# Will this change to a Trainium2 kernel pass its check?

The kernel runs 3 model parts in a row (stable3, qwenmoe, mobilellm) on the 8 cores of one Trainium2 chip. It is written with Tile and Bass and kept as a source tree under src/, which a build step joins into one file. The check builds it, runs it in the instruction-level simulator with the race detector on, and compares the outputs with a reference. The source before the change passes.

## The change

~~~diff
--- a/src/common/arena.py
+++ b/src/common/arena.py
@@ -5,8 +5,8 @@
     "tab32": ([128, WIDTH], F32), "tab16": ([128, WIDTH], BF16), "place": ([128, 4, 96], BF16), "minus_half": ([128, 12], F32),
     "stat": ([128, 64], F32), "x_all": ([96, 2560], BF16), "vec_in": ([10, 512], BF16), "rows": ([4, 864], BF16), "gates_in": ([96, 3], BF16), "vec1f": ([128, 2, 20], F32),
     "hid1": ([128, 7, 96], BF16), "y0": ([128, 512], BF16), "gain2": ([128, 512], BF16), "gates": ([128, 3, 96], F32),
-    "hid2": ([128, 12, 96], BF16), "part_a": ([96, 1152], BF16), "part_o": ([96, 1408], BF16),
-    "got_a": ([96, 1152], BF16), "got_o": ([96, 1408], BF16), "y1a": ([96, 384], BF16), "y1b": ([64, 448], BF16), "y0r": ([32, 512], BF16),
+    "hid2": ([128, 12, 96], BF16), "part2": ([96, 2048], BF16), "part_o": ([96, 512], BF16),
+    "got2": ([96, 2048], BF16), "got_o": ([96, 512], BF16), "y1a": ([96, 384], BF16), "y1b": ([64, 448], BF16), "y0r": ([32, 512], BF16),
     "xt": ([128, 2, 48], BF16), "xg": ([128, 2, 48], BF16), "sq3": ([128, 2, 48], F32), "ga": ([128, 2], F32), "turn": ([128, 128], BF16),
     "gm": ([128, 2], F32), "qk": ([128, 384], BF16), "v_new": ([32, 384], BF16), "qt": ([128, 3, 4, 6], BF16),
     "p": ([108, 193], F32), "pb": ([108, 193], BF16), "pt": ([96, 2, 108], BF16), "dg": ([108, 108], BF16), "pn": ([6, 108], BF16),
--- a/src/common/exchange.py
+++ b/src/common/exchange.py
@@ -3,8 +3,9 @@
 from concourse.replica_groups import get_cc_xor_peer_info
 from src.common.kit import CORES, F32
 LANDINGS = {
-    "y0 parts": ("got1",), "h2": ("ht2",), "y0 rows": ("out0",), "y1 parts": ("gotf",), "qkv parts": ("gq",), "mix": ("mt_all",),
-    "h4": ("h4a", "h4b", "ss_all"), "mlp parts": ("got4",), "row parts": ("got_a", "got_o"), "y2 rows": ("out2",), "rest rows": ("out0r", "out1"),
+    "y0 parts": ("got1",), "h2": ("ht2",), "y1 parts": ("gotf",), "qkv parts": ("gq",), "y1 row parts": ("got2",), "mix": ("mt_all",),
+    "rows": ("out0", "out1"), "h4": ("h4a", "h4b", "ss_all"), "rest parts": ("got_o",), "mlp parts": ("got4",), "rest rows": ("out0r",),
+    "y2 rows": ("out2",),
 }
 class Exchange:
     def __init__(self, kit):
@@ -22,17 +23,16 @@
         return self
     def broadcast(self, dst, src, **pattern):
         return self.cc.remote_dma_broadcast_einops(dst, src, remote_sem=self.came, **pattern)
-    def expect(self, count):
-        self.cc.wait_inc(self.came, count, acquire=[t[:] for t in self.tensors])
-    def rows_to_owners(self, *pairs):
+    def expect(self, count, hold=False):
+        self.cc.wait_inc(self.came, count, acquire=[t[:] for t in self.tensors], block_collective=hold)
+    def rows_to_owners(self, dst, src):
         n = 0
-        for dst, src in pairs:
-            for half in range(2):
-                rows = slice(48 * half, 48 * half + 48)
-                n += self.broadcast(dst[rows, :], src[rows, :], rearrange="R (S t) n -> S (R t) n", sizes={"t": 6})
+        for half in range(2):
+            rows = slice(48 * half, 48 * half + 48)
+            n += self.broadcast(dst[rows, :], src[rows, :], rearrange="R (S t) n -> S (R t) n", sizes={"t": 6})
         self.expect(n)
-    def features_to_owners(self, dst, src, width):
-        self.expect(self.broadcast(dst[:], src[0:48, :], rearrange="R q (S n) -> S q R n", sizes={"n": width}))
+    def features_to_owners(self, dst, src, width, hold=False):
+        self.expect(self.broadcast(dst[:], src[0:48, 0:CORES * width], rearrange="R q (S n) -> S q R n", sizes={"n": width}), hold)
     def sequences_to_owners(self, dst, src):
         self.expect(self.broadcast(dst[:].bitcast(F32), src[:].bitcast(F32), rearrange="R (S t) n -> S (R t) n", sizes={"t": 6}))
     def slots_to_all(self, dst, src):
@@ -49,10 +49,12 @@
             peer = get_cc_xor_peer_info(arm.logical, rank, node_id_4=arm.node_id_4)
             to = {"rid": peer.peer_routing_id, "pnc": peer.peer_pid, "write_sem": self.came.sem}
             moves = [([bass.Src(src)], [bass.Dst(place(rank), **to)]) for place, src in pieces]
-            self.cc.remote_dma_fused([bass.RemoteDMATransfer(pieces=moves, dma_engine_mask=peer.peer_dma_mask)])
+            engines = [e for e in range(16) if peer.peer_dma_mask >> e & 1]
+            hands = [moves[i::len(engines)] for i in range(min(len(engines), len(moves)))]
+            self.cc.remote_dma_fused([bass.RemoteDMATransfer(pieces=hand, dma_engine_mask=1 << e) for e, hand in zip(engines, hands)])
             if rank == 0:
                 come = [get_cc_xor_peer_info(arm.logical + r, r, node_id_4=arm.node_id_4).peer_dma_mask for r in range(CORES)]
-                self.expect(sum(bin(m).count("1") for m in come))
+                self.expect(sum(min(bin(m).count("1"), len(moves)) for m in come))
 def row_pieces(out, src, blocks, width, first=0):
     def place(half, n):
         return lambda r: out[48 * half + 6 * r:48 * half + 6 * r + 6, first + width * n:first + width * n + width]
--- a/src/common/outputs.py
+++ b/src/common/outputs.py
@@ -1,22 +1,14 @@
 from src.common.lines import section
-BANKS = {"y1a": 5, "y1b": 6, "y0r": 7}
-ROWS = {"y1a": (3, 384, "got_a", 0), "y0r": (1, 512, "got_o", 0), "y1b": (2, 448, "got_o", 512)}
-def rows(kit):
-    nc, mem, pe, dve, act = kit.nc, kit.mem, kit.lines["pe"], kit.lines["dve"], kit.lines["act"]
-    with section(kit, "rows") as sec:
-        for n, (name, (blocks, width, got, first)) in enumerate(ROWS.items()):
-            ps = mem.bank[BANKS[name]]
-            for c in range(blocks):
-                at = first + width * c
-                mm = nc.tensor.matmul(ps[32 * c:32 * c + 32, 0:width], lhsT=kit.c16["fold12"][:96, :], rhs=mem[got][:, at:at + width],
-                                      start=True, stop=True, tile_position=(0, 32 * c))
-            folded = pe.inc(mm)
-            eng, line, copy = ((nc.vector, dve, nc.vector.tensor_copy), (nc.scalar, act, nc.scalar.copy))[n % 2]
-            pe.wait(eng, folded)
-            line.inc(copy(out=mem[name][:], in_=ps[:32 * blocks, 0:width]))
-        for line in (dve, act):
-            for name in (*ROWS, "got_a", "got_o", "tab16"):
-                sec.ends(line, line.total, mem[name])
-            for b in BANKS.values():
-                sec.ends(line, line.total, mem.bank[b])
+def rows(kit, name, got, first, blocks, width, bank):
+    nc, mem, pe, dve = kit.nc, kit.mem, kit.lines["pe"], kit.lines["dve"]
+    with section(kit, f"rows_{name}") as sec:
+        ps = mem.bank[bank]
+        for n in range(blocks):
+            at = first + width * n
+            mm = nc.tensor.matmul(ps[32 * n:32 * n + 32, 0:width], lhsT=kit.c16["fold12"][:96, :], rhs=mem[got][:, at:at + width],
+                                  start=True, stop=True, tile_position=(0, 32 * n))
+        pe.wait(nc.vector, pe.inc(mm))
+        done = dve.inc(nc.vector.tensor_copy(out=mem[name][:], in_=ps[:32 * blocks, 0:width]))
+        for t in (mem[name], mem[got], mem["tab16"], ps):
+            sec.ends(dve, done, t)
 
--- a/src/common/stream.py
+++ b/src/common/stream.py
@@ -11,12 +11,16 @@
     tensor: object = None
     ready: int = 0
     line: object = None
+    rank: int = 0
     after: int = -1
     dmas: list = field(default_factory=list)
 class Stream:
-    def __init__(self, kit, loads):
+    def __init__(self, kit, loads, late):
         self.kit, self.loads, self.issued, self.released = kit, loads, 0, 0
         self.by_name = {ld.name: ld for ld in loads}
+        self.order = [ld for ld in loads if ld.name not in late] + [self.by_name[n] for n in late]
+        for i, ld in enumerate(self.order):
+            ld.rank = i
         self.lines = [Line(kit.tc, f"load{i}") for i in range(SEMS)]
         for line in self.lines:
             kit.lines[line.name] = line
@@ -29,8 +33,10 @@
             if at + n > RING:
                 at = 0
             ld.tensor = self.kit.mem.put(f"w{i}", ld.shape, BF16, self.kit.mem.ring_at + at)
-            over = [k for k, (a, b) in enumerate(spans) if a < at + n and at < b]
-            ld.after = max([i - SEMS] + over)
+            over = [self.loads[k].rank for k, (a, b) in enumerate(spans) if a < at + n and at < b]
+            if i >= SEMS:
+                over.append(self.loads[i - SEMS].rank)
+            ld.after = max(over, default=-1)
             spans.append((at, at + n))
             at += n
             ld.line, ld.dmas = self.lines[i % SEMS], ld.pieces(ld.tensor)
@@ -56,16 +62,17 @@
         ld.line.wait(engine, ld.ready)
         return ld.tensor
     def free(self, inst, name):
-        assert self.loads[self.released].name == name, (name, self.loads[self.released].name)
+        assert self.order[self.released].name == name, (name, self.order[self.released].name)
         self.released += 1
         self.freed.inc(inst)
     def count_of(self, name):
-        return self.loads.index(self.by_name[name]) + 1
+        return self.by_name[name].rank + 1
     def begin(self):
         self.first = self.released, self.issued
     def ends(self, sec):
         for i in range(self.first[0], self.released):
-            sec.ends(self.freed, i + 1, self.loads[i].tensor)
-        for ld in self.loads[max(self.released, self.first[1]):self.issued]:
-            sec.ends(ld.line, ld.ready, ld.tensor)
+            sec.ends(self.freed, i + 1, self.order[i].tensor)
+        for ld in self.loads[self.first[1]:self.issued]:
+            if ld.rank >= self.released:
+                sec.ends(ld.line, ld.ready, ld.tensor)
 
--- a/src/mobilellm/mlp.py
+++ b/src/mobilellm/mlp.py
@@ -13,7 +13,7 @@
     rstd = pool.inc(nc.gpsimd.tensor_tensor(out=st[:48, 51:52], in0=st[:48, 50:51], in1=mem["minus_half"][:48, 0:1], op=ALU.pow))
     pool.wait(nc.vector, rstd)
     return dve.inc(nc.vector.tensor_scalar(out=mem["rdiag"][:], in0=kit.c32["ident"][:48, 0:48], scalar1=st[:48, 51:52], scalar2=None, op0=ALU.mult))
-def run(kit):
+def run(kit, upto):
     nc, mem, stream = kit.nc, kit.mem, kit.stream
     pe, act, dve, freed = (kit.lines[n] for n in ("pe", "act", "dve", "freed"))
     r3 = mem["r4"][:].rearrange("p (o t) -> p o t", o=1).broadcast_to([128, HID, 48])
@@ -26,6 +26,8 @@
                     h = mem["h4a"][:, k, :] if k < 8 else mem["h4b"][:]
                     mm = nc.tensor.matmul(mem.bank[b][:, 48 * m:48 * m + 48], lhsT=w[:, k, 128 * m:128 * m + 128], rhs=h,
                                           start=k == 0, stop=k == TILES - 1)
+                    if m == k == 0 and name == "gate":
+                        stream.issue(upto, hold=(pe, pe.inc(mm)))
             stream.free(mm, f"mo_{name}")
             if name == "gate":
                 dve.wait(nc.tensor, diag)
--- a/src/qwenmoe/config.py
+++ b/src/qwenmoe/config.py
@@ -24,13 +24,13 @@
     return out
 def loads_down(ins, part, cols):
     first, end = cols[0][0], cols[-1][0] + cols[-1][1]
-    cut = {"a": 640, "b": 512}[part]
+    cuts = {"a": ((0, end - first),), "b": ((0, 512), (512, end - first))}[part]
     out = []
     for e in range(EXPERTS):
         w = matrix(ins, "down", e)[:, first:end]
         main, tail = w[0:256].rearrange("(k p) n -> p k n", p=128), w[256:352]
         def pieces(t, main=main, tail=tail):
-            return [(dst[..., a:b], src[..., a:b]) for a, b in ((0, cut), (cut, end - first)) for dst, src in ((t[:, 0:2, :], main), (t[:96, 2, :], tail))]
+            return [(dst[..., a:b], src[..., a:b]) for a, b in cuts for dst, src in ((t[:, 0:2, :], main), (t[:96, 2, :], tail))]
         out.append(Load(f"qw_down_{part}{e}", [128, 3, end - first], pieces))
     return out
 
--- a/src/qwenmoe/experts.py
+++ b/src/qwenmoe/experts.py
@@ -3,7 +3,6 @@
 def matmuls(kit, e, free):
     nc, mem, stream = kit.nc, kit.mem, kit.stream
     ht = mem["ht2"][:].rearrange("p r (k u t) -> p k u r t", k=16, u=2)
-    began = None
     for name, bank in (("gate", GATE[e % 2]), ("up", UP[e % 2])):
         for line, count in free:
             line.wait(nc.tensor, count)
@@ -17,10 +16,8 @@
                         mm = nc.tensor.matmul(mem.bank[bank][:rows, 96 * m:96 * m + 96], lhsT=w[:, c % STEP, at:at + rows],
                                               rhs=ht[:, J * c + j], start=c == 0 and j == 0 and m == 0,
                                               stop=c == CHUNKS - 1 and j == J - 1, skip_group_check=True)
-                        began = began or kit.lines["pe"].inc(mm)
             stream.free(mm, load)
         free = []
-    return began
 def hidden(kit, e, silu_read, tmp_read):
     nc, mem = kit.nc, kit.mem
     act, dve, freed = kit.lines["act"], kit.lines["dve"], kit.lines["freed"]
--- a/src/qwenmoe/layer.py
+++ b/src/qwenmoe/layer.py
@@ -7,20 +7,19 @@
     with section(kit, "qwenmoe") as sec:
         for name in ("sparse", "kt"):
             sec.ends(lines["pool"], lines["pool"].inc(nc.gpsimd.memset(mem[name][:], 0.0)), mem[name])
+        kit.stream.issue(upto)
         down.seed(kit, DOWN_A, A)
         read, hid = [(0, lines["dve"].entry)] * 2, [lines["dve"].entry]
         for e in range(EXPERTS):
-            began = experts.matmuls(kit, e, [] if e < 2 else [(lines["act"], read[e][0]), (lines["dve"], read[e][1])])
-            if e == 0:
-                kit.stream.issue(upto, hold=(lines["pe"], began))
+            experts.matmuls(kit, e, [] if e < 2 else [(lines["act"], read[e][0]), (lines["dve"], read[e][1])])
             silu, done, shown = experts.hidden(kit, e, read[e][1], hid[e])
             read.append((silu, done))
             hid.append(shown)
         done = down.matmuls(kit, "a", DOWN_A, A, hid[1:])
-        counts = down.store(kit, "a", DOWN_A, A, done, mem["part_a"], 0)
-        warm(kit, 7, 6)
+        counts = down.store(kit, "a", DOWN_A, A, done, mem["part2"], 0)
+        warm(kit, 7, 2)
         for line, count in counts.items():
-            for name in ("ht2", "silu2", "tmp2", "hid2", "gates", "part_a", "place", "y0"):
+            for name in ("ht2", "silu2", "tmp2", "hid2", "gates", "part2", "place", "y0"):
                 sec.ends(line, count, mem[name])
             for b in range(7):
                 sec.ends(line, count, mem.bank[b])
@@ -39,9 +38,9 @@
     mem = kit.mem
     with section(kit, "qw_rest_end") as sec:
         done = down.matmuls(kit, "b", DOWN_B, B, experts=(2, 3))
-        counts = down.store(kit, "b", DOWN_B, B, done, mem["part_o"], 512)
+        counts = down.store(kit, "b", DOWN_B, B, done, mem["part2"], 1152)
         for line, count in counts.items():
-            for name in ("hid2", "part_o"):
+            for name in ("hid2", "part2"):
                 sec.ends(line, count, mem[name])
             for b in DOWN_B:
                 sec.ends(line, count, mem.bank[b])
--- a/src/schedule.py
+++ b/src/schedule.py
@@ -17,50 +17,54 @@
 def loads(ins):
     b = qwenmoe_config.loads_down(ins, "b", qwenmoe_config.B)
     return (stable3_config.loads(ins) + qwenmoe_config.loads_in(ins) + qwenmoe_config.loads_down(ins, "a", qwenmoe_config.A)
-            + mobilellm_config.loads_project(ins) + mobilellm_config.loads_past(ins, "k") + mobilellm_config.loads_past(ins, "v")
-            + b[:2] + mobilellm_config.loads_out(ins) + b[2:] + stable3_rest.loads(ins) + mobilellm_config.loads_mlp(ins))
+            + b[:2] + mobilellm_config.loads_project(ins) + mobilellm_config.loads_past(ins, "k") + b[2:]
+            + mobilellm_config.loads_past(ins, "v") + stable3_rest.loads(ins) + mobilellm_config.loads_out(ins) + mobilellm_config.loads_mlp(ins))
+LATE = []
 def run(tc, ins, outs):
     kit = Kit(tc, ins, outs)
     mem = kit.mem = Arena(kit.nc)
     kit.lines = {name: Line(tc, name) for name in ("xin", "tab", "vin", "small", "place", "pe", "act", "dve", "pool")}
     with mem.stack, tc.manual_schedule(engines={EngineType.Pool, EngineType.SP}), Exchange(kit) as x:
-        kit.stream = Stream(kit, loads(ins))
+        kit.stream = Stream(kit, loads(ins), LATE)
         consts.embed(kit)
         first_layer(kit, mem, x)
         second_layer(kit, mem, x)
         third_layer(kit, mem, x)
 def first_layer(kit, mem, x):
-    stable3.run(kit, "qw_up11")
-    x.at("y0 parts").rows_to_owners((mem["got1"], mem["part1"]))
+    stable3.run(kit, "qw_up31")
+    x.at("y0 parts").rows_to_owners(mem["got1"], mem["part1"])
 def second_layer(kit, mem, x):
     vectors.spread(kit)
     head.run(kit)
     x.at("h2").slots_to_all(mem["ht2"], mem["h2t"])
     qwenmoe.run(kit, "mo_k")
-    x.at("y1 parts").features_to_owners(mem["gotf"], mem["part_a"], MINE)
+    x.at("y1 parts").features_to_owners(mem["gotf"], mem["part2"], MINE)
+    qwenmoe.rest_begin(kit)
 def third_layer(kit, mem, x):
     nc, outs = kit.nc, kit.outs
-    project.run(kit, "qw_down_b1")
+    project.run(kit, "mo_v")
     x.at("qkv parts").sequences_to_owners(mem["gq"], mem["pq"])
-    x.at("y0 rows").to_rank0(row_pieces(mem["out0"], mem["y0"], 4, 512))
     keys.run(kit)
+    qwenmoe.rest_end(kit)
     attend.run(kit, "mo_gate")
+    x.at("y1 row parts").rows_to_owners(mem["got2"], mem["part2"])
     x.at("mix").slots_to_all(mem["mt_all"], mem["mt"])
-    qwenmoe.rest_begin(kit)
+    stable3_rest.run(kit)
+    out.run(kit, "mo_up")
+    x.at("h4").mine_to_all(mem["h4a"], mem["h4b"], mem["pay"], mem["ss_row"], mem["ss_all"])
+    outputs.rows(kit, "y1a", "got2", 0, 3, 384, 5)
+    outputs.rows(kit, "y1b", "got2", 1152, 2, 448, 6)
+    mlp.run(kit, "mo_down")
+    x.at("rest parts").rows_to_owners(mem["got_o"], mem["part_o"])
+    x.at("rows").to_rank0(row_pieces(mem["out0"], mem["y0"], 4, 512) + row_pieces(mem["out1"], mem["y1a"], 3, 384)
+                          + row_pieces(mem["out1"], mem["y1b"], 2, 448, 1152))
     nc.sync.dma_start(out=outs[0][:, 0:2048], in_=mem["out0"][:])
-    out.run(kit, "mo_down")
-    x.at("h4").mine_to_all(mem["h4a"], mem["h4b"], mem["pay"], mem["ss_row"], mem["ss_all"])
-    qwenmoe.rest_end(kit)
-    stable3_rest.run(kit)
-    x.at("row parts").rows_to_owners((mem["got_a"], mem["part_a"]), (mem["got_o"], mem["part_o"]))
-    mlp.run(kit)
+    nc.sync.dma_start(out=outs[1][:, :], in_=mem["out1"][:])
     x.at("mlp parts").features_to_owners(mem["got4"], mem["part4"], MINE)
-    outputs.rows(kit)
-    x.at("rest rows").to_rank0(row_pieces(mem["out1"], mem["y1a"], 3, 384) + row_pieces(mem["out1"], mem["y1b"], 2, 448, 1152)
-                               + row_pieces(mem["out0r"], mem["y0r"], 1, 512))
+    outputs.rows(kit, "y0r", "got_o", 0, 1, 512, 6)
+    x.at("rest rows").to_rank0(row_pieces(mem["out0r"], mem["y0r"], 1, 512))
     finish.run(kit)
     x.at("y2 rows").to_rank0([(lambda r: mem["out2"][:, MINE * r:MINE * r + MINE], mem["y2"][:])])
-    nc.sync.dma_start(out=outs[1][:, :], in_=mem["out1"][:])
     nc.sync.dma_start(out=outs[0][:, 2048:], in_=mem["out0r"][:])
     nc.sync.dma_start(out=outs[2][:, :], in_=mem["out2"][:])
 
--- a/src/stable3/config.py
+++ b/src/stable3/config.py
@@ -18,7 +18,7 @@
     wd = ins["stable3_w_down"]
     for d in range(3):
         src = wd[256 * d:256 * d + 256, 0:MAIN].rearrange("(k p) n -> p k n", p=128)
-        out.append(Load(f"st_down{d}", [128, PER_LOAD, MAIN], lambda t, src=src: [(t[..., a:a + 1024], src[..., a:a + 1024]) for a in (0, 1024)]))
-    out.append(Load("st_down3", [96, 1, MAIN], lambda t: [(t[:, 0, a:a + 1024], wd[768:864, a:a + 1024]) for a in (0, 1024)]))
+        out.append(Load(f"st_down{d}", [128, PER_LOAD, MAIN], lambda t, src=src: [(t[:], src)]))
+    out.append(Load("st_down3", [96, 1, MAIN], lambda t: [(t[:, 0, :], wd[768:864, 0:MAIN])]))
     return out
 
--- a/src/stable3/rest.py
+++ b/src/stable3/rest.py
@@ -17,7 +17,7 @@
             mm = nc.tensor.matmul(ps, lhsT=mem["hid1"][:HID[i], i, :], rhs=w[:HID[i], i, :], start=False, stop=i == 6)
         stream.free(mm, "st_rest")
         freed.wait(nc.vector, stream.count_of("st_rest"))
-        done = dve.inc(nc.vector.tensor_copy(out=mem["part_o"][:, 0:512], in_=ps))
+        done = dve.inc(nc.vector.tensor_copy(out=mem["part_o"][:], in_=ps))
         for name in ("x_all", "hid1", "tab16", "part_o"):
             sec.ends(dve, done, mem[name])
         sec.ends(dve, done, mem.bank[BANK])
~~~

## Review

The diff reorders the loads in src/schedule.py and reworks in src/common/stream.py which release a load waits for. The question here is how a load gets its ring bytes, which earlier releases it waits for, and which queue issues it.

~~~text
$ cat -n src/common/stream.py | sed -n '1,75p'
1	from dataclasses import dataclass, field
2	from src.common.arena import RING, size_of
3	from src.common.kit import BF16
4	from src.common.lines import Line
5	SEMS = 16
6	@dataclass
7	class Load:
8	    name: str
9	    shape: list
10	    pieces: object
11	    tensor: object = None
12	    ready: int = 0
13	    line: object = None
14	    after: int = -1
15	    dmas: list = field(default_factory=list)
16	class Stream:
17	    def __init__(self, kit, loads):
18	        self.kit, self.loads, self.issued, self.released = kit, loads, 0, 0
19	        self.by_name = {ld.name: ld for ld in loads}
20	        self.lines = [Line(kit.tc, f"load{i}") for i in range(SEMS)]
21	        for line in self.lines:
22	            kit.lines[line.name] = line
23	        self.freed = kit.lines["freed"] = Line(kit.tc, "freed")
24	        self.plan()
25	    def plan(self):
26	        at, spans, counts = 0, [], [0] * SEMS
27	        for i, ld in enumerate(self.loads):
28	            n = size_of(ld.shape, BF16)
29	            if at + n > RING:
30	                at = 0
31	            ld.tensor = self.kit.mem.put(f"w{i}", ld.shape, BF16, self.kit.mem.ring_at + at)
32	            over = [k for k, (a, b) in enumerate(spans) if a < at + n and at < b]
33	            ld.after = max([i - SEMS] + over)
34	            spans.append((at, at + n))
35	            at += n
36	            ld.line, ld.dmas = self.lines[i % SEMS], ld.pieces(ld.tensor)
37	            counts[i % SEMS] += 16 * len(ld.dmas)
38	            ld.ready = counts[i % SEMS]
39	        for i in range(1, len(self.loads)):
40	            self.loads[i].after = max(self.loads[i].after, self.loads[i - 1].after)
41	    def issue(self, upto, hold=None):
42	        sync = self.kit.nc.sync
43	        if hold:
44	            hold[0].wait(sync, hold[1])
45	        last = self.loads.index(self.by_name[upto])
46	        while self.issued <= last:
47	            ld = self.loads[self.issued]
48	            if ld.after >= 0:
49	                self.freed.wait(sync, ld.after + 1)
50	            for dst, src in ld.dmas:
51	                count = ld.line.inc(sync.dma_start(out=dst, in_=src), 16)
52	            assert count == ld.ready
53	            self.issued += 1
54	    def wait(self, engine, name):
55	        ld = self.by_name[name]
56	        ld.line.wait(engine, ld.ready)
57	        return ld.tensor
58	    def free(self, inst, name):
59	        assert self.loads[self.released].name == name, (name, self.loads[self.released].name)
60	        self.released += 1
61	        self.freed.inc(inst)
62	    def count_of(self, name):
63	        return self.loads.index(self.by_name[name]) + 1
64	    def begin(self):
65	        self.first = self.released, self.issued
66	    def ends(self, sec):
67	        for i in range(self.first[0], self.released):
68	            sec.ends(self.freed, i + 1, self.loads[i].tensor)
69	        for ld in self.loads[max(self.released, self.first[1]):self.issued]:
70	            sec.ends(ld.line, ld.ready, ld.tensor)
~~~

A load gets ring bytes in list order (lines 27-35) and SP waits freed to after+1 (48-49), so list order and sizes decide. The diff replaces part_a and got_a by part2 and got2 and resizes part_o and got_o in src/common/arena.py; which addresses and ring size apply there?

~~~text
$ cat -n src/common/arena.py | sed -n '1,75p'
1	from contextlib import ExitStack
2	from src.common.consts import WIDTH
3	from src.common.kit import BF16, F32
4	FIXED = {
5	    "tab32": ([128, WIDTH], F32), "tab16": ([128, WIDTH], BF16), "place": ([128, 4, 96], BF16), "minus_half": ([128, 12], F32),
6	    "stat": ([128, 64], F32), "x_all": ([96, 2560], BF16), "vec_in": ([10, 512], BF16), "rows": ([4, 864], BF16), "gates_in": ([96, 3], BF16), "vec1f": ([128, 2, 20], F32),
7	    "hid1": ([128, 7, 96], BF16), "y0": ([128, 512], BF16), "gain2": ([128, 512], BF16), "gates": ([128, 3, 96], F32),
8	    "hid2": ([128, 12, 96], BF16), "part_a": ([96, 1152], BF16), "part_o": ([96, 1408], BF16),
9	    "got_a": ([96, 1152], BF16), "got_o": ([96, 1408], BF16), "y1a": ([96, 384], BF16), "y1b": ([64, 448], BF16), "y0r": ([32, 512], BF16),
10	    "xt": ([128, 2, 48], BF16), "xg": ([128, 2, 48], BF16), "sq3": ([128, 2, 48], F32), "ga": ([128, 2], F32), "turn": ([128, 128], BF16),
11	    "gm": ([128, 2], F32), "qk": ([128, 384], BF16), "v_new": ([32, 384], BF16), "qt": ([128, 3, 4, 6], BF16),
12	    "p": ([108, 193], F32), "pb": ([108, 193], BF16), "pt": ([96, 2, 108], BF16), "dg": ([108, 108], BF16), "pn": ([6, 108], BF16),
13	    "mt": ([128, 9, 6], BF16), "mt_all": ([128, 8, 54], BF16), "x2": ([128, 2, 48], F32), "sq4": ([128, 2, 48], F32), "pay": ([128, 2, 48], BF16),
14	    "ss_row": ([1, 48], F32), "ss_all": ([8, 48], F32), "h4a": ([128, 8, 48], BF16), "h4b": ([128, 48], BF16), "rdiag": ([48, 48], F32),
15	    "r4": ([128, 48], F32), "gate4": ([128, 144], F32), "up4": ([128, 144], F32), "silu4": ([128, 144], F32), "hid4": ([128, 3, 48], BF16),
16	    "part4": ([48, 1152], BF16), "got4": ([48, 8, 144], BF16), "y2": ([48, 144], BF16), "out2": ([48, 1152], BF16),
17	    "got1": ([96, 2048], BF16), "ht2": ([128, 8, 192], BF16), "gotf": ([48, 8, 144], BF16), "gq": ([48, 1922], BF16),
18	    "out0": ([96, 2048], BF16), "out0r": ([96, 512], BF16), "out1": ([96, 2048], BF16),
19	}
20	ZONES = {
21	    "low": {
22	        "z1": (0, [96, 2560], BF16), "ht1": (5120, [128, 20, 96], BF16), "silu1": (8960, [128, 672], F32), "part1": (11648, [96, 2048], BF16),
23	        "kt": (0, [128, 18, 194], BF16), "sparse": (7008, [128, 18 * 134], BF16), "pq": (11840, [48, 1922], BF16), 
24	    },
25	    "high": {
26	        "h2": (0, [128, 512], BF16), "h2t": (1024, [128, 16, 12], BF16), "turn_parts": (1408, [128, 2, 128], F32), "sq2": (2432, [128, 512], F32),
27	        "place32": (4480, [128, 4, 96], F32),
28	        "silu2": (0, [128, 2, 288], F32), "tmp2": (2304, [128, 288], F32),
29	    },
30	}
31	RING = 112 * 1024
32	def size_of(shape, dtype):
33	    n = 4 if dtype == F32 else 2
34	    for d in shape[1:]:
35	        n *= d
36	    return -(-n // 32) * 32
37	class Arena:
38	    def __init__(self, nc):
39	        self.nc, self.stack, self.t = nc, ExitStack(), {}
40	        self.start = -(-nc.sbuf_base // 32) * 32
41	        at = 0
42	        for name, (shape, dtype) in FIXED.items():
43	            self.put(name, shape, dtype, at)
44	            at += size_of(shape, dtype)
45	        for uses in ZONES.values():
46	            for name, (offset, shape, dtype) in uses.items():
47	                self.put(name, shape, dtype, at + offset)
48	            at += max(offset + size_of(shape, dtype) for offset, shape, dtype in uses.values())
49	        self.ring_at = at
50	        self.total = at + RING
51	        self.fence = self.stack.enter_context(nc.sbuf_tensor("arena", [128, self.total // 2], BF16))
52	        self.bank = [self.stack.enter_context(nc.psum_tensor(f"bank{i}", [128, 512], F32)) for i in range(8)]
53	    def put(self, name, shape, dtype, at):
54	        self.t[name] = self.nc.alloc_sbuf_tensor_at(name, shape, dtype, offset=self.start + at)
55	        return self.t[name]
56	    def __getitem__(self, name):
57	        return self.t[name]
~~~

Arena lines 8-9 and the diff both give the parts 2560 columns, so fixed offsets after them stay; the ring holds 112 KiB per partition. Open hazards: landing counts and arrival semaphores in the rewritten to_rank0, SP blocking, ring reuse. Which semaphores, queues and waits does src/common/exchange.py use?

~~~text
$ cat -n src/common/exchange.py | sed -n '1,64p'
1	import concourse.bass as bass
2	from concourse.engine_type import EngineType
3	from concourse.replica_groups import get_cc_xor_peer_info
4	from src.common.kit import CORES, F32
5	LANDINGS = {
6	    "y0 parts": ("got1",), "h2": ("ht2",), "y0 rows": ("out0",), "y1 parts": ("gotf",), "qkv parts": ("gq",), "mix": ("mt_all",),
7	    "h4": ("h4a", "h4b", "ss_all"), "mlp parts": ("got4",), "row parts": ("got_a", "got_o"), "y2 rows": ("out2",), "rest rows": ("out0r", "out1"),
8	}
9	class Exchange:
10	    def __init__(self, kit):
11	        self.kit, self.mem = kit, kit.mem
12	        names = dict.fromkeys(t for ts in LANDINGS.values() for t in ts)
13	        self.opened = kit.tc.collective(replica_groups=[list(range(CORES))], shared_outs=[kit.mem[t][:] for t in names], sems=len(LANDINGS))
14	    def __enter__(self):
15	        self.cc = self.opened.__enter__()
16	        self.sem = dict(zip(LANDINGS, self.cc.sems))
17	        return self
18	    def __exit__(self, *what):
19	        return self.opened.__exit__(*what)
20	    def at(self, name):
21	        self.came, self.tensors = self.sem[name], [self.mem[t] for t in LANDINGS[name]]
22	        return self
23	    def broadcast(self, dst, src, **pattern):
24	        return self.cc.remote_dma_broadcast_einops(dst, src, remote_sem=self.came, **pattern)
25	    def expect(self, count):
26	        self.cc.wait_inc(self.came, count, acquire=[t[:] for t in self.tensors])
27	    def rows_to_owners(self, *pairs):
28	        n = 0
29	        for dst, src in pairs:
30	            for half in range(2):
31	                rows = slice(48 * half, 48 * half + 48)
32	                n += self.broadcast(dst[rows, :], src[rows, :], rearrange="R (S t) n -> S (R t) n", sizes={"t": 6})
33	        self.expect(n)
34	    def features_to_owners(self, dst, src, width):
35	        self.expect(self.broadcast(dst[:], src[0:48, :], rearrange="R q (S n) -> S q R n", sizes={"n": width}))
36	    def sequences_to_owners(self, dst, src):
37	        self.expect(self.broadcast(dst[:].bitcast(F32), src[:].bitcast(F32), rearrange="R (S t) n -> S (R t) n", sizes={"t": 6}))
38	    def slots_to_all(self, dst, src):
39	        flat = src[:] if len(src.shape) == 2 else src[:].rearrange("p k t -> p (k t)")
40	        self.expect(self.broadcast(dst[:], flat, repeat="R p f -> S p R f"))
41	    def mine_to_all(self, slots, stack, pay, row, rows):
42	        n = self.broadcast(slots[:], pay[:, 0, :], repeat="R p f -> S p R f")
43	        n += self.broadcast(stack[:], pay[:16, 1, :], repeat="R q f -> S (R q) f")
44	        n += self.broadcast(rows[:], row[:], repeat="R o f -> S (R o) f")
45	        self.expect(n)
46	    def to_rank0(self, pieces):
47	        for arm in self.kit.tc.SwitchCoreId([EngineType.Pool], n=128):
48	            rank = arm.logical % CORES
49	            peer = get_cc_xor_peer_info(arm.logical, rank, node_id_4=arm.node_id_4)
50	            to = {"rid": peer.peer_routing_id, "pnc": peer.peer_pid, "write_sem": self.came.sem}
51	            moves = [([bass.Src(src)], [bass.Dst(place(rank), **to)]) for place, src in pieces]
52	            self.cc.remote_dma_fused([bass.RemoteDMATransfer(pieces=moves, dma_engine_mask=peer.peer_dma_mask)])
53	            if rank == 0:
54	                come = [get_cc_xor_peer_info(arm.logical + r, r, node_id_4=arm.node_id_4).peer_dma_mask for r in range(CORES)]
55	                self.expect(sum(bin(m).count("1") for m in come))
56	def row_pieces(out, src, blocks, width, first=0):
57	    def place(half, n):
58	        return lambda r: out[48 * half + 6 * r:48 * half + 6 * r + 6, first + width * n:first + width * n + width]
59	    return [(place(half, n), src[32 * n + 6 * half:32 * n + 6 * half + 6, 0:width]) for n in range(blocks) for half in range(2)]
~~~

Each landing name has its own semaphore (line 16), which closes shared counts between exchanges; whether wait_inc holds up Pool was not shown. The diff moves rest_begin and rest_end around project.run and keys.run; which PSUM banks do project.run and keys.run take?

~~~text
$ grep -rnE 'bank\[|BANK|DOWN_[AB]|^[A-Z_0-9, ]+ = |warm\(|\.seed\(|SCORE|B = ' src/mobilellm
src/mobilellm/config.py:2:D, MINE = 1152, 144
src/mobilellm/config.py:3:SEQ, GROUPS, HEADS, E = 6, 6, 3, 64
src/mobilellm/config.py:4:PAIRS = SEQ * GROUPS // 2
src/mobilellm/config.py:5:PITCH = 134
src/mobilellm/config.py:6:KEYS = 193
src/mobilellm/config.py:7:NEW = 96
src/mobilellm/config.py:8:TILES = 9
src/mobilellm/config.py:9:HID = 3
src/mobilellm/config.py:10:ROWS_MINE = [(0, 128), (128, 16)]
src/mobilellm/config.py:11:PROJECT = (0, 1, 2, 3, 4)
src/mobilellm/config.py:12:XT, SQ, SPARE = 7, 6, 5
src/mobilellm/config.py:13:KEY_FLIP = (5, 6)
src/mobilellm/mlp.py:5:GATE, UP, SUM, SCALE, DOWN = 0, 1, 2, 3, (4, 7, 2)
src/mobilellm/mlp.py:9:    total = pe.inc(nc.tensor.matmul(mem.bank[SUM][:48, 0:1], lhsT=mem["ss_all"][:], rhs=kit.c32["ones"][:8, 0:1], start=True, stop=True))
src/mobilellm/mlp.py:11:    var = dve.inc(nc.vector.tensor_scalar(out=st[:48, 50:51], in0=mem.bank[SUM][:48, 0:1], scalar1=1.0 / D, scalar2=1e-6, op0=ALU.mult, op1=ALU.add))
src/mobilellm/mlp.py:27:                    mm = nc.tensor.matmul(mem.bank[b][:, 48 * m:48 * m + 48], lhsT=w[:, k, 128 * m:128 * m + 128], rhs=h,
src/mobilellm/mlp.py:32:                spread = pe.inc(nc.tensor.matmul(mem.bank[SCALE][:, 0:48], lhsT=kit.c32["ones"][:48, :], rhs=mem["rdiag"][:], start=True, stop=True))
src/mobilellm/mlp.py:34:        dve.wait(nc.vector, dve.inc(nc.vector.tensor_copy(out=mem["r4"][:], in_=mem.bank[SCALE][:, 0:48])))
src/mobilellm/mlp.py:39:            scaled.append(dve.inc(nc.vector.tensor_tensor(out=out, in0=mem.bank[b][:, 0:144].rearrange("p (m t) -> p m t", m=HID), in1=r3, op=ALU.mult)))
src/mobilellm/mlp.py:45:        warm(kit, SPARE, 4)
src/mobilellm/mlp.py:51:                mm = nc.tensor.matmul(mem.bank[b][:48, 0:384], lhsT=mem["hid4"][:, m, :], rhs=w[:, m, 384 * c:384 * c + 384], start=m == 0, stop=m == HID - 1)
src/mobilellm/mlp.py:60:            line.inc(copy(out=mem["part4"][:, 384 * c:384 * c + 384], in_=mem.bank[DOWN[c]][:48, 0:384]))
src/mobilellm/mlp.py:65:                sec.ends(line, line.total, mem.bank[b])
src/mobilellm/project.py:12:                mm = nc.tensor.matmul(mem.bank[XT][:rows, 64 * i:64 * i + 48], lhsT=got[:, r, first:first + rows], rhs=kit.c16["ident"][:48, 0:48],
src/mobilellm/project.py:18:            copied = nc.vector.tensor_copy(out=xt[:rows, i, :], in_=mem.bank[XT][:rows, 64 * i:64 * i + 48])
src/mobilellm/project.py:26:        warm(kit, SPARE, 3)
src/mobilellm/project.py:34:                    mm = nc.tensor.matmul(mem.bank[SQ][:48, 0:1], lhsT=sq[:rows, i, :], rhs=kit.c32["ones"][:rows, 0:1], start=i == 0, stop=i == 1)
src/mobilellm/project.py:40:                mm = nc.tensor.matmul(mem.bank[b][:48, 0:384], lhsT=xg[:rows, i, :], rhs=rhs, start=i == 0, stop=i == 1)
src/mobilellm/project.py:47:                nc.vector.tensor_copy(out=pq[:, 1920:1922].bitcast(F32), in_=mem.bank[SQ][:48, 0:1])
src/mobilellm/project.py:53:            last = op(out=pq[:, 384 * c:384 * c + 384], in_=mem.bank[b][:48, 0:384])
src/mobilellm/project.py:60:                sec.ends(line, line.total, mem.bank[b])
src/mobilellm/finish.py:3:SUM = 0
src/mobilellm/finish.py:8:            nc.tensor.matmul(mem.bank[SUM][:48, first:first + rows], lhsT=mem["x2"][:rows, i, :], rhs=kit.c32["ident"][:rows, 0:rows],
src/mobilellm/finish.py:11:            mm = nc.tensor.matmul(mem.bank[SUM][:48, 0:144], lhsT=kit.c16["ident"][:48, 0:48], rhs=mem["got4"][:, r, :], start=False, stop=r == 7,
src/mobilellm/finish.py:14:        done = dve.inc(nc.vector.tensor_copy(out=mem["y2"][:], in_=mem.bank[SUM][:48, 0:144]))
src/mobilellm/finish.py:17:        sec.ends(dve, done, mem.bank[SUM])
src/mobilellm/attend.py:5:QK, V, SS, FLIP, ROT, SCORES, MIX, PN = (0, 3), 1, 2, 4, 7, 0, 2, 1
src/mobilellm/attend.py:15:            mm = nc.tensor.matmul(mem.bank[b][32 * c:32 * c + 32, 0:192], lhsT=fold, rhs=gq[:, at:at + 192], start=True, stop=True,
src/mobilellm/attend.py:20:    nc.tensor.matmul(mem.bank[SS][:32, 0:1], lhsT=kit.c32["fold6"][:48, 0:32], rhs=squares, start=True, stop=True)
src/mobilellm/attend.py:21:    summed = pe.inc(nc.tensor.matmul(mem.bank[SS][:108, 1:2], lhsT=kit.c32["rows18"][:48, :], rhs=squares, start=True, stop=True))
(65 lines in all)
~~~

src/qwenmoe/layer.py holds rest_begin and rest_end, which the diff of src/schedule.py places around other sections. Which banks do they hold, and which tiles end where?

~~~text
$ cat -n src/qwenmoe/layer.py | sed -n '1,52p'
1	from src.common.lines import section
2	from src.common.warm import warm
3	from src.qwenmoe import down, experts
4	from src.qwenmoe.config import A, B, DOWN_A, DOWN_B, EXPERTS
5	def run(kit, upto):
6	    nc, mem, lines = kit.nc, kit.mem, kit.lines
7	    with section(kit, "qwenmoe") as sec:
8	        for name in ("sparse", "kt"):
9	            sec.ends(lines["pool"], lines["pool"].inc(nc.gpsimd.memset(mem[name][:], 0.0)), mem[name])
10	        down.seed(kit, DOWN_A, A)
11	        read, hid = [(0, lines["dve"].entry)] * 2, [lines["dve"].entry]
12	        for e in range(EXPERTS):
13	            began = experts.matmuls(kit, e, [] if e < 2 else [(lines["act"], read[e][0]), (lines["dve"], read[e][1])])
14	            if e == 0:
15	                kit.stream.issue(upto, hold=(lines["pe"], began))
16	            silu, done, shown = experts.hidden(kit, e, read[e][1], hid[e])
17	            read.append((silu, done))
18	            hid.append(shown)
19	        done = down.matmuls(kit, "a", DOWN_A, A, hid[1:])
20	        counts = down.store(kit, "a", DOWN_A, A, done, mem["part_a"], 0)
21	        warm(kit, 7, 6)
22	        for line, count in counts.items():
23	            for name in ("ht2", "silu2", "tmp2", "hid2", "gates", "part_a", "place", "y0"):
24	                sec.ends(line, count, mem[name])
25	            for b in range(7):
26	                sec.ends(line, count, mem.bank[b])
27	        for t in (mem["gain2"], mem["tab16"], mem.bank[7]):
28	            sec.ends(lines["act"], lines["act"].total, t)
29	def rest_begin(kit):
30	    mem, freed = kit.mem, kit.lines["freed"]
31	    with section(kit, "qw_rest_begin") as sec:
32	        down.seed(kit, DOWN_B, B)
33	        down.matmuls(kit, "b", DOWN_B, B, experts=(0, 1))
34	        for name in ("hid2", "place", "y0"):
35	            sec.ends(freed, freed.total, mem[name])
36	        for b in DOWN_B:
37	            sec.ends(freed, freed.total, mem.bank[b])
38	def rest_end(kit):
39	    mem = kit.mem
40	    with section(kit, "qw_rest_end") as sec:
41	        done = down.matmuls(kit, "b", DOWN_B, B, experts=(2, 3))
42	        counts = down.store(kit, "b", DOWN_B, B, done, mem["part_o"], 512)
43	        for line, count in counts.items():
44	            for name in ("hid2", "part_o"):
45	                sec.ends(line, count, mem[name])
46	            for b in DOWN_B:
47	                sec.ends(line, count, mem.bank[b])
~~~

The grep showed project.run on PROJECT 0-4, XT 7, SQ 6 and SPARE 5, and KEY_FLIP at 5 and 6, while rest_begin leaves DOWN_B sums open (layer.py 31-37) for rest_end. Which banks are DOWN_B, defined in the src/qwenmoe/config.py that layer.py imports, and how large are the loads?

~~~text
$ cat -n src/qwenmoe/config.py | sed -n '1,45p'
1	from src.common.stream import Load
2	D, F = 2048, 352
3	EXPERTS = 4
4	J = 2
5	TILES = 16
6	CHUNKS = TILES // J
7	HID = [128, 128, 96]
8	GATE, UP = (0, 2), (1, 3)
9	HALVES = 2
10	STEP = CHUNKS // HALVES
11	A = [(0, 384), (384, 384), (768, 384)]
12	B = [(1152, 448), (1600, 448)]
13	DOWN_A, DOWN_B = (4, 5, 6), (5, 6)
14	def matrix(ins, name, e):
15	    return ins[f"qwenmoe_w_{name}"][e] if e < 3 else ins[f"qwenmoe_w_s{name[0]}"]
16	def loads_in(ins):
17	    out = []
18	    for e in range(EXPERTS):
19	        for name in ("gate", "up"):
20	            w = matrix(ins, name, e).rearrange("(c p j) n -> p c (j n)", p=128, j=J)
21	            for h in range(HALVES):
22	                src = w[:, STEP * h:STEP * h + STEP]
23	                out.append(Load(f"qw_{name}{e}{h}", [128, STEP, J * F], lambda t, src=src: [(t[:], src)]))
24	    return out
25	def loads_down(ins, part, cols):
26	    first, end = cols[0][0], cols[-1][0] + cols[-1][1]
27	    cut = {"a": 640, "b": 512}[part]
28	    out = []
29	    for e in range(EXPERTS):
30	        w = matrix(ins, "down", e)[:, first:end]
31	        main, tail = w[0:256].rearrange("(k p) n -> p k n", p=128), w[256:352]
32	        def pieces(t, main=main, tail=tail):
33	            return [(dst[..., a:b], src[..., a:b]) for a, b in ((0, cut), (cut, end - first)) for dst, src in ((t[:, 0:2, :], main), (t[:96, 2, :], tail))]
34	        out.append(Load(f"qw_down_{part}{e}", [128, 3, end - first], pieces))
35	    return out
~~~

The bank clash hangs on what project.run, which after the diff follows rest_begin, writes into the banks that src/mobilellm/config.py line 12 names SQ and SPARE. Which matmuls land there, at which rows and columns, and with which start flags?

~~~text
$ cat -n src/mobilellm/project.py | sed -n '1,62p'
1	from src.common.kit import ALU, F32
2	from src.common.lines import section
3	from src.common.warm import warm
4	from src.mobilellm.config import PROJECT, ROWS_MINE, SPARE, SQ, XT
5	def run(kit, upto):
6	    nc, mem, lines, stream = kit.nc, kit.mem, kit.lines, kit.stream
7	    pe, act, dve = lines["pe"], lines["act"], lines["dve"]
8	    got, xt, xg, sq, pq = mem["gotf"], mem["xt"], mem["xg"], mem["sq3"], mem["pq"]
9	    with section(kit, "mo_project") as sec:
10	        for i, (first, rows) in enumerate(ROWS_MINE):
11	            for r in range(8):
12	                mm = nc.tensor.matmul(mem.bank[XT][:rows, 64 * i:64 * i + 48], lhsT=got[:, r, first:first + rows], rhs=kit.c16["ident"][:48, 0:48],
13	                                      start=r == 0, stop=r == 7)
14	        folded = pe.inc(mm)
15	        stream.issue(upto, hold=(pe, folded))
16	        pe.wait(nc.vector, folded)
17	        for i, (first, rows) in enumerate(ROWS_MINE):
18	            copied = nc.vector.tensor_copy(out=xt[:rows, i, :], in_=mem.bank[XT][:rows, 64 * i:64 * i + 48])
19	        dve.wait(nc.vector, dve.inc(copied))
20	        for i, (first, rows) in enumerate(ROWS_MINE):
21	            scaled = nc.vector.tensor_scalar(out=xg[:rows, i, :], in0=xt[:rows, i, :], scalar1=mem["ga"][:rows, i:i + 1], scalar2=None, op0=ALU.mult)
22	        scaled = dve.inc(scaled)
23	        for i, (first, rows) in enumerate(ROWS_MINE):
24	            squared = nc.vector.tensor_tensor(out=sq[:rows, i, :], in0=xt[:rows, i, :], in1=xt[:rows, i, :], op=ALU.mult)
25	        squared = dve.inc(squared)
26	        warm(kit, SPARE, 3)
27	        w = stream.wait(nc.tensor, "mo_qkv")
28	        dve.wait(nc.tensor, scaled)
29	        done = []
30	        for c, b in enumerate(PROJECT):
31	            if c == 2:
32	                dve.wait(nc.tensor, squared)
33	                for i, (first, rows) in enumerate(ROWS_MINE):
34	                    mm = nc.tensor.matmul(mem.bank[SQ][:48, 0:1], lhsT=sq[:rows, i, :], rhs=kit.c32["ones"][:rows, 0:1], start=i == 0, stop=i == 1)
35	                summed = pe.inc(mm)
36	            for i, (first, rows) in enumerate(ROWS_MINE):
37	                rhs = w[:rows, i, 384 * c:384 * c + 384]
38	                if c < 3:
39	                    rhs = rhs.rearrange("p (g h e) -> p h g e", g=2, h=3)
40	                mm = nc.tensor.matmul(mem.bank[b][:48, 0:384], lhsT=xg[:rows, i, :], rhs=rhs, start=i == 0, stop=i == 1)
41	            if c < 4:
42	                done.append(pe.inc(mm))
43	        stream.free(mm, "mo_qkv")
44	        for c, b in enumerate(PROJECT):
45	            if c == 2:
46	                pe.wait(nc.vector, summed)
47	                nc.vector.tensor_copy(out=pq[:, 1920:1922].bitcast(F32), in_=mem.bank[SQ][:48, 0:1])
48	            eng, line, op = ((nc.vector, dve, nc.vector.tensor_copy), (nc.scalar, act, nc.scalar.copy))[c % 2]
49	            if c < 4:
50	                pe.wait(eng, done[c])
51	            else:
52	                lines["freed"].wait(eng, stream.count_of("mo_qkv"))
53	            last = op(out=pq[:, 384 * c:384 * c + 384], in_=mem.bank[b][:48, 0:384])
54	            if c >= 3:
55	                line.inc(last)
56	        for line in (act, dve):
57	            for name in ("gotf", "xt", "xg", "sq3", "pq", "ga", "gain2", "tab16", "tab32"):
58	                sec.ends(line, line.total, mem[name])
59	            for b in (*PROJECT, SQ, XT, SPARE):
60	                sec.ends(line, line.total, mem.bank[b])
~~~

DOWN_B is (5, 6) (config.py 13), and project.run puts a start matmul into bank 6 at [:48, 0:1] (34) and warms bank 5 (26). keys.run follows it in the diff before rest_end; what does it write into KEY_FLIP banks 5 and 6, in what type and extent?

~~~text
$ cat -n src/mobilellm/keys.py | sed -n '1,45p'
1	from src.common.kit import BF16
2	from src.common.lines import section
3	from src.common.warm import warm
4	from src.mobilellm.config import E, KEY_FLIP, NEW, PAIRS
5	def run(kit):
6	    nc, mem, lines, stream = kit.nc, kit.mem, kit.lines, kit.stream
7	    pe = lines["pe"]
8	    with section(kit, "mo_keys") as sec:
9	        raw = stream.wait(nc.tensor, "mo_k")
10	        copied = []
11	        for n, first in enumerate(range(0, PAIRS, 5)):
12	            pairs = range(first, min(PAIRS, first + 5))
13	            ps = mem.bank[KEY_FLIP[n % 2]][:].bitcast(BF16)
14	            if n >= 2:
15	                copied[n - 2][0].wait(nc.tensor, copied[n - 2][1])
16	            for i in pairs:
17	                for half in range(2):
18	                    at = 192 * (i - first) + 96 * half
19	                    for g in range(2):
20	                        op = nc.tensor.transpose(ps[64 * g:64 * g + 64, at:at + 96], raw[:, 2 * i + g, E * half:E * half + E],
21	                                                 kit.c16["ident"][:96, 0:96], tile_position=(0, 64 * g))
22	            eng, line, copy = ((nc.vector, lines["dve"], nc.vector.tensor_copy), (nc.scalar, lines["act"], nc.scalar.copy))[n % 2]
23	            if i == PAIRS - 1:
24	                stream.free(op, "mo_k")
25	                lines["freed"].wait(eng, stream.count_of("mo_k"))
26	            else:
27	                pe.wait(eng, pe.inc(op))
28	            m = len(pairs)
29	            src = ps[:, 0:192 * m].rearrange("p (i h s) -> p i h s", i=m, h=2)
30	            dst = mem["kt"][:, first:first + m, 0:2 * (NEW + 1)].rearrange("p i (h s) -> p i h s", h=2)[:, :, :, 0:NEW]
31	            copied.append((line, line.inc(copy(out=dst, in_=src))))
32	        warm(kit, 7, 7)
33	        for line in (lines["act"], lines["dve"]):
34	            for name in ("kt", "gain2", "tab16"):
35	                sec.ends(line, line.total, mem[name])
36	            for b in (*KEY_FLIP, 7):
37	                sec.ends(line, line.total, mem.bank[b])
~~~

rest_begin and rest_end both call src/qwenmoe/down.py (layer.py 32-33, 41-42). Does seed alone open the sums, do the later experts accumulate with start false, and which rows and columns does store read?

~~~text
$ cat -n src/qwenmoe/down.py | sed -n '1,50p'
1	from src.qwenmoe.config import EXPERTS, HID
2	def pieces(cols):
3	    out = []
4	    for i, (first, width) in enumerate(cols):
5	        a = first
6	        while a < first + width:
7	            end = min(first + width, (a // 512 + 1) * 512)
8	            out.append((i, a - first, a // 512, a % 512, end - a))
9	            a = end
10	    return out
11	def seed(kit, banks, cols):
12	    nc, mem = kit.nc, kit.mem
13	    seen = set()
14	    for i, at, n, src, width in pieces(cols):
15	        nc.tensor.matmul(mem.bank[banks[i]][:96, at:at + width], lhsT=mem["place"][:, n, :], rhs=mem["y0"][:, src:src + width],
16	                         start=i not in seen, stop=False, skip_group_check=True)
17	        seen.add(i)
18	def matmuls(kit, part, banks, cols, hid_ready=None, experts=range(EXPERTS)):
19	    nc, mem, pe, stream = kit.nc, kit.mem, kit.lines["pe"], kit.stream
20	    base, done = cols[0][0], []
21	    for e in experts:
22	        load = f"qw_down_{part}{e}"
23	        w = stream.wait(nc.tensor, load)
24	        if hid_ready:
25	            kit.lines["dve"].wait(nc.tensor, hid_ready[e])
26	        last = e == EXPERTS - 1
27	        order = [(m, i) for i in range(len(cols)) for m in range(3)] if last else [(m, i) for m in range(3) for i in range(len(cols))]
28	        for m, i in order:
29	            first, width = cols[i]
30	            mm = nc.tensor.matmul(mem.bank[banks[i]][:96, 0:width], lhsT=mem["hid2"][:HID[m], 3 * e + m, :],
31	                                  rhs=w[:HID[m], m, first - base:first - base + width], start=False, stop=last and m == 2, skip_group_check=True)
32	            if last and m == 2 and i < len(cols) - 1:
33	                done.append(pe.inc(mm))
34	        stream.free(mm, load)
35	    return done
36	def store(kit, part, banks, cols, done, dst, at):
37	    nc, mem = kit.nc, kit.mem
38	    base = cols[0][0]
39	    counts = {}
40	    for i, (first, width) in enumerate(cols):
41	        eng, line, op = ((nc.vector, kit.lines["dve"], nc.vector.tensor_copy), (nc.scalar, kit.lines["act"], nc.scalar.copy))[i % 2]
42	        if i < len(cols) - 1:
43	            kit.lines["pe"].wait(eng, done[i])
44	        else:
45	            kit.lines["freed"].wait(eng, kit.stream.count_of(f"qw_down_{part}3"))
46	        a = at + first - base
47	        counts[line] = line.inc(op(out=dst[:, a:a + width], in_=mem.bank[banks[i]][:96, 0:width]))
48	    return counts
~~~

keys.py 13 and 20 transpose K pairs over banks 5 and 6, and down.py 31 accumulates experts 2 and 3 with start false on the same columns. Does lib define the block_collective argument added to expect, limit the sems, and what does skip_group_check decide?

~~~text
$ grep -rnE 'block_collective|skip_group_check|pending_zero|def remote_dma_fused|def wait_inc|sems: int|len\(.*pieces\)' lib/concourse
(library or docs, not printed)
~~~

The grep showed wait_inc taking block_collective, default False (tile.py 734), so that argument is defined; no sems limit or skip_group_check meaning appeared. It pointed to a message at open_sends.py 656 that names wait_inc with block_collective=True. Does the send accounting there refuse to_rank0's changed transfers?

~~~text
$ cat -n lib/concourse/open_sends.py | sed -n '590,669p'
(library or docs, not printed)
~~~

The same grep pointed to tile.py 655, a line that names block_collective=True for what is sent on a slot. The diff raises the transfers per to_rank0 where there is more than one move and passes hold as block_collective; which sends must be covered, and by what kind of wait?

~~~text
$ cat -n lib/concourse/tile.py | sed -n '640,719p'
(library or docs, not printed)
~~~

The open_sends.py lines judge descriptor-ring resets, not source overwrites. The new to_rank0 sum counts for each peer its engines, but no more than there are moves; coverage of the sends was not settled. The meaning of skip_group_check stays unseen. Does the check return wrong values, from the overwritten sums in banks 5 and 6?

## Verdict

1. The diff moves rest_begin ahead of project.run and rest_end behind keys.run. Before, project.run and keys.run both preceded rest_begin.
2. rest_begin seeds y0 and adds experts 0 and 1 (layer.py 32-33) in DOWN_B, banks 5 and 6 (qwenmoe/config.py 13). It stores nothing, so the sums stay in PSUM until rest_end.
3. project.run warms SPARE, bank 5 (project.py 26), and starts a new sum in SQ, bank 6, at [:48, 0:1] (34).
4. keys.run transposes K into banks 5 and 6 on 128 partitions (keys.py 13, 20). A group of five pairs spans 5*192 = 960 BF16 columns, 480 F32 words, which covers the 448 sum columns in each bank.
5. rest_end runs experts 2 and 3 with start=False (down.py 31) and stores the result (47). Section ends order these accesses likely without a race, but do not preserve the sums. The seed and experts 0 and 1 are overwritten, so y1 columns 1152 to 2047 come out wrong.
6. Arrival counts: each landing has its own semaphore (exchange.py 16); block_collective exists, default False (tile.py 734). Send completion coverage remains open, judged lighter.
7. Ring: loads wait for freed in order (stream.py 48-49), and LATE is empty. Sizes of the Stable and MobileLLM loads were not read, so an SP deadlock stays open but unlikely. Part tiles keep 2560 columns.
8. A PSUM group check or NaN is open.

Forecast: wrong values.

## The check

~~~text
tile_stack_stable3_qwenmoe_mobilellm.py: 30 modules, 1306 lines
Relative error of output 0 in the simulator: 3.066e-03
Relative error of output 1 in the simulator: 5.840e-01
Relative error of output 2 in the simulator: 6.289e-03
E   AssertionError: relative error 5.839942e-01 > 2e-2 in output 1
E   assert 0.5839941832122754 < 0.02
1 failed
~~~

## Finding the cause

Only output 1 fails, at 0.584, while outputs 0 and 2 pass, which agrees with overwritten y1 sums in banks 5 and 6. Freeing those banks means moving SQ, SPARE and KEY_FLIP; where does src/ use these names, the shared warm routine and the bank lists?

~~~text
$ grep -rnE 'SPARE|KEY_FLIP|\bSQ\b|\bXT\b|DOWN_B|def warm|def section|\(\*' src
src/qwenmoe/config.py:13:DOWN_A, DOWN_B = (4, 5, 6), (5, 6)
src/qwenmoe/layer.py:4:from src.qwenmoe.config import A, B, DOWN_A, DOWN_B, EXPERTS
src/qwenmoe/layer.py:31:        down.seed(kit, DOWN_B, B)
src/qwenmoe/layer.py:32:        down.matmuls(kit, "b", DOWN_B, B, experts=(0, 1))
src/qwenmoe/layer.py:35:        for b in DOWN_B:
src/qwenmoe/layer.py:40:        done = down.matmuls(kit, "b", DOWN_B, B, experts=(2, 3))
src/qwenmoe/layer.py:41:        counts = down.store(kit, "b", DOWN_B, B, done, mem["part2"], 1152)
src/qwenmoe/layer.py:45:            for b in DOWN_B:
src/qwenmoe/head.py:49:            for b in (*FOLD, SUM, *FLIP):
src/mobilellm/config.py:12:XT, SQ, SPARE = 7, 6, 5
src/mobilellm/config.py:13:KEY_FLIP = (5, 6)
src/mobilellm/mlp.py:4:from src.mobilellm.config import D, HID, SPARE, TILES
src/mobilellm/mlp.py:47:        warm(kit, SPARE, 4)
src/mobilellm/mlp.py:66:            for b in (GATE, UP, SUM, SCALE, SPARE, *DOWN):
src/mobilellm/project.py:4:from src.mobilellm.config import PROJECT, ROWS_MINE, SPARE, SQ, XT
src/mobilellm/project.py:12:                mm = nc.tensor.matmul(mem.bank[XT][:rows, 64 * i:64 * i + 48], lhsT=got[:, r, first:first + rows], rhs=kit.c16["ident"][:48, 0:48],
src/mobilellm/project.py:18:            copied = nc.vector.tensor_copy(out=xt[:rows, i, :], in_=mem.bank[XT][:rows, 64 * i:64 * i + 48])
src/mobilellm/project.py:26:        warm(kit, SPARE, 3)
src/mobilellm/project.py:34:                    mm = nc.tensor.matmul(mem.bank[SQ][:48, 0:1], lhsT=sq[:rows, i, :], rhs=kit.c32["ones"][:rows, 0:1], start=i == 0, stop=i == 1)
src/mobilellm/project.py:47:                nc.vector.tensor_copy(out=pq[:, 1920:1922].bitcast(F32), in_=mem.bank[SQ][:48, 0:1])
src/mobilellm/project.py:59:            for b in (*PROJECT, SQ, XT, SPARE):
src/mobilellm/keys.py:4:from src.mobilellm.config import E, KEY_FLIP, NEW, PAIRS
src/mobilellm/keys.py:13:            ps = mem.bank[KEY_FLIP[n % 2]][:].bitcast(BF16)
src/mobilellm/keys.py:36:            for b in (*KEY_FLIP, 7):
src/common/warm.py:1:def warm(kit, bank, count):
src/common/lines.py:20:def section(kit, name):
src/common/exchange.py:20:        return self.opened.__exit__(*what)
src/build.py:117:            outer += [x for x in (*(y.annotation for y in args), getattr(n, "returns", None)) if x]
src/build.py:127:            for x in (*n.bases, *n.keywords, *n.decorator_list):
src/build.py:184:        for x in (*m.imports, *sorted(m.strong)):
~~~

project.py line 59 lists SQ, XT and SPARE as ending tiles, so sharing a bank would list it twice. What does ends in src/common/lines.py, imported at project.py line 2, do with a bank listed twice, and how does a section order its banks?

~~~text
$ cat -n src/common/lines.py | sed -n '1,75p'
1	from contextlib import contextmanager
2	class Line:
3	    def __init__(self, tc, name):
4	        self.sem = tc.alloc_semaphore(name)
5	        self.name = name
6	        self.total = 0
7	        self.entry = 0
8	    def inc(self, inst, n=1):
9	        inst.then_inc(self.sem, n)
10	        self.total += n
11	        return self.total
12	    def wait(self, engine, count):
13	        engine.wait_ge(self.sem, max(0, count - self.entry))
14	class Section:
15	    def __init__(self):
16	        self.done = {}
17	    def ends(self, line, count, *tensors):
18	        self.done.setdefault((line.sem, count - line.entry), []).extend(t[:] for t in tensors)
19	@contextmanager
20	def section(kit, name):
21	    for line in kit.lines.values():
22	        line.entry = line.total
23	    kit.stream.begin()
24	    sec = Section()
25	    with kit.tc.tile_critical(name=name, done=sec.done):
26	        yield sec
27	        kit.stream.ends(sec)
28	        for line in kit.lines.values():
29	            if line.total > line.entry:
30	                sec.done.setdefault((line.sem, line.total - line.entry), [])
~~~

project.py line 26 warms SPARE ahead of the projection sums. Which rows, columns and flags do the matmuls in src/common/warm.py, imported at project.py line 3, use, and would the warm-up be harmless in one of the PROJECT banks?

~~~text
$ cat -n src/common/warm.py | sed -n '1,30p'
1	def warm(kit, bank, count):
2	    for _ in range(count):
3	        kit.nc.tensor.matmul(kit.mem.bank[bank][:], lhsT=kit.c16["ident"], rhs=kit.mem["gain2"][:], start=True, stop=True)
~~~

The earlier grep showed src/mobilellm/mlp.py warming SPARE too, at line 45, with DOWN at banks 4, 7 and 2. If SPARE moves to bank 4, does anything in mlp.py still live there, and which bank list ends the section?

~~~text
$ cat -n src/mobilellm/mlp.py | sed -n '1,68p'
1	from src.common.kit import ACT, ALU
2	from src.common.lines import section
3	from src.common.warm import warm
4	from src.mobilellm.config import D, HID, SPARE, TILES
5	GATE, UP, SUM, SCALE, DOWN = 0, 1, 2, 3, (4, 7, 2)
6	def scale(kit):
7	    nc, mem, st = kit.nc, kit.mem, kit.mem["stat"]
8	    pe, dve, pool = (kit.lines[n] for n in ("pe", "dve", "pool"))
9	    total = pe.inc(nc.tensor.matmul(mem.bank[SUM][:48, 0:1], lhsT=mem["ss_all"][:], rhs=kit.c32["ones"][:8, 0:1], start=True, stop=True))
10	    pe.wait(nc.vector, total)
11	    var = dve.inc(nc.vector.tensor_scalar(out=st[:48, 50:51], in0=mem.bank[SUM][:48, 0:1], scalar1=1.0 / D, scalar2=1e-6, op0=ALU.mult, op1=ALU.add))
12	    dve.wait(nc.gpsimd, var)
13	    rstd = pool.inc(nc.gpsimd.tensor_tensor(out=st[:48, 51:52], in0=st[:48, 50:51], in1=mem["minus_half"][:48, 0:1], op=ALU.pow))
14	    pool.wait(nc.vector, rstd)
15	    return dve.inc(nc.vector.tensor_scalar(out=mem["rdiag"][:], in0=kit.c32["ident"][:48, 0:48], scalar1=st[:48, 51:52], scalar2=None, op0=ALU.mult))
16	def run(kit, upto):
17	    nc, mem, stream = kit.nc, kit.mem, kit.stream
18	    pe, act, dve, freed = (kit.lines[n] for n in ("pe", "act", "dve", "freed"))
19	    r3 = mem["r4"][:].rearrange("p (o t) -> p o t", o=1).broadcast_to([128, HID, 48])
20	    with section(kit, "mo_mlp") as sec:
21	        diag = scale(kit)
22	        for name, b in (("gate", GATE), ("up", UP)):
23	            w = stream.wait(nc.tensor, f"mo_{name}")
24	            for m in range(HID):
25	                for k in range(TILES):
26	                    h = mem["h4a"][:, k, :] if k < 8 else mem["h4b"][:]
27	                    mm = nc.tensor.matmul(mem.bank[b][:, 48 * m:48 * m + 48], lhsT=w[:, k, 128 * m:128 * m + 128], rhs=h,
28	                                          start=k == 0, stop=k == TILES - 1)
29	                    if m == k == 0 and name == "gate":
30	                        stream.issue(upto, hold=(pe, pe.inc(mm)))
31	            stream.free(mm, f"mo_{name}")
32	            if name == "gate":
33	                dve.wait(nc.tensor, diag)
34	                spread = pe.inc(nc.tensor.matmul(mem.bank[SCALE][:, 0:48], lhsT=kit.c32["ones"][:48, :], rhs=mem["rdiag"][:], start=True, stop=True))
35	        pe.wait(nc.vector, spread)
36	        dve.wait(nc.vector, dve.inc(nc.vector.tensor_copy(out=mem["r4"][:], in_=mem.bank[SCALE][:, 0:48])))
37	        scaled = []
38	        for name, b in (("gate", GATE), ("up", UP)):
39	            freed.wait(nc.vector, stream.count_of(f"mo_{name}"))
40	            out = mem[f"{name}4"][:].rearrange("p (m t) -> p m t", m=HID)
41	            scaled.append(dve.inc(nc.vector.tensor_tensor(out=out, in0=mem.bank[b][:, 0:144].rearrange("p (m t) -> p m t", m=HID), in1=r3, op=ALU.mult)))
42	        dve.wait(nc.scalar, scaled[0])
43	        silu = act.inc(nc.scalar.activation(out=mem["silu4"][:], in_=mem["gate4"][:], func=ACT.Silu))
44	        act.wait(nc.vector, silu)
45	        dve.wait(nc.vector, scaled[1])
46	        hid = dve.inc(nc.vector.tensor_tensor(out=mem["hid4"][:].rearrange("p m t -> p (m t)"), in0=mem["silu4"][:], in1=mem["up4"][:], op=ALU.mult))
47	        warm(kit, SPARE, 4)
48	        w = stream.wait(nc.tensor, "mo_down")
49	        dve.wait(nc.tensor, hid)
50	        done = []
51	        for c, b in enumerate(DOWN):
52	            for m in range(HID):
53	                mm = nc.tensor.matmul(mem.bank[b][:48, 0:384], lhsT=mem["hid4"][:, m, :], rhs=w[:, m, 384 * c:384 * c + 384], start=m == 0, stop=m == HID - 1)
54	            if c < 2:
55	                done.append(pe.inc(mm))
56	        stream.free(mm, "mo_down")
57	        for c, (eng, line, copy) in enumerate(((nc.vector, dve, nc.vector.tensor_copy), (nc.scalar, act, nc.scalar.copy), (nc.vector, dve, nc.vector.tensor_copy))):
58	            if c < 2:
59	                pe.wait(eng, done[c])
60	            else:
61	                freed.wait(eng, stream.count_of("mo_down"))
62	            line.inc(copy(out=mem["part4"][:, 384 * c:384 * c + 384], in_=mem.bank[DOWN[c]][:48, 0:384]))
63	        for line in (dve, act):
64	            for name in ("h4a", "h4b", "ss_all", "stat", "minus_half", "rdiag", "r4", "gate4", "up4", "silu4", "hid4", "part4", "gain2", "tab16", "tab32"):
65	                sec.ends(line, line.total, mem[name])
66	            for b in (GATE, UP, SUM, SCALE, SPARE, *DOWN):
67	                sec.ends(line, line.total, mem.bank[b])
~~~

Duplicates are gathered as listed (lines.py 18). The patch drops the names that would newly repeat banks 7 and 4, while bank 2 stays twice in the mlp.py list (SUM and DOWN, mlp.py 5 and 66). Warm fills a whole bank with start=True (warm.py 3), and mlp.py writes bank 4 as DOWN after its warm-up. Does output 1 pass once banks 5 and 6 are left to the sums?

Output 1 fails with relative error 0.584; the moved rest_begin in second_layer keeps unfinished y1 sums in DOWN_B, banks 5 and 6 (qwenmoe/config.py 13), until rest_end. In between, project.run warms bank 5 (project.py 26) and starts its square sum in bank 6 (34), then keys.run transposes K over both banks (keys.py 13, 20). rest_end runs experts 2 and 3 only after that. In the patch K flips through banks 0 and 1. SQ takes bank 7, safe because PE waits for squared (project.py 32), which follows the DVE reads of XT. The warm-up takes bank 4, in project.py and mlp.py ahead of PE matmuls that start anew there. The early rest_begin stays.

~~~diff
--- a/src/mobilellm/config.py
+++ b/src/mobilellm/config.py
@@ -9,8 +9,8 @@
 HID = 3
 ROWS_MINE = [(0, 128), (128, 16)]
 PROJECT = (0, 1, 2, 3, 4)
-XT, SQ, SPARE = 7, 6, 5
-KEY_FLIP = (5, 6)
+XT, SQ, SPARE = 7, 7, 4
+KEY_FLIP = (0, 1)
 def loads_project(ins):
     def pieces(t):
         out = []
--- a/src/mobilellm/mlp.py
+++ b/src/mobilellm/mlp.py
@@ -63,6 +63,6 @@
         for line in (dve, act):
             for name in ("h4a", "h4b", "ss_all", "stat", "minus_half", "rdiag", "r4", "gate4", "up4", "silu4", "hid4", "part4", "gain2", "tab16", "tab32"):
                 sec.ends(line, line.total, mem[name])
-            for b in (GATE, UP, SUM, SCALE, SPARE, *DOWN):
+            for b in (GATE, UP, SUM, SCALE, *DOWN):
                 sec.ends(line, line.total, mem.bank[b])
 
--- a/src/mobilellm/project.py
+++ b/src/mobilellm/project.py
@@ -56,6 +56,6 @@
         for line in (act, dve):
             for name in ("gotf", "xt", "xg", "sq3", "pq", "ga", "gain2", "tab16", "tab32"):
                 sec.ends(line, line.total, mem[name])
-            for b in (*PROJECT, SQ, XT, SPARE):
+            for b in (*PROJECT, XT):
                 sec.ends(line, line.total, mem.bank[b])
 
~~~

The check should pass: output 1 should fall below the 2e-2 limit because the seed and experts 0 and 1 survive in banks 5 and 6 until rest_end. Outputs 0 and 2 should stay near 3e-3 and 6e-3, likely with no new race or build refusal.

~~~text
tile_stack_stable3_qwenmoe_mobilellm.py: 30 modules, 1306 lines
Relative error of output 0 in the simulator: 3.066e-03
Relative error of output 1 in the simulator: 4.716e-03
Relative error of output 2 in the simulator: 6.289e-03
1 passed
~~~

The fix was run again with one part left out at a time (lines of the changed kernel):
- src/mobilellm/config.py:12: needed; without it: E   AssertionError: relative error 5.839942e-01 > 2e-2 in output 1
- src/mobilellm/mlp.py:66: not needed, the check passes without it.
- src/mobilellm/project.py:59: not needed, the check passes without it.

What is left of the fix, which passes:

~~~diff
--- a/src/mobilellm/config.py
+++ b/src/mobilellm/config.py
@@ -9,8 +9,8 @@
 HID = 3
 ROWS_MINE = [(0, 128), (128, 16)]
 PROJECT = (0, 1, 2, 3, 4)
-XT, SQ, SPARE = 7, 6, 5
-KEY_FLIP = (5, 6)
+XT, SQ, SPARE = 7, 7, 4
+KEY_FLIP = (0, 1)
 def loads_project(ins):
     def pieces(t):
         out = []
~~~

## Why

The change calls rest_begin before project.run and rest_end right after keys.run. rest_begin leaves unfinished y1 sums in DOWN_B, PSUM banks 5 and 6 (src/qwenmoe/config.py 13). project.run then warms bank 5 and starts a sum in bank 6, and keys.run transposes K into both, so the seed and the shares of experts 0 and 1 are overwritten before rest_end; output 1 failed at 0.584. With XT, SQ, SPARE at 7, 7, 4 and KEY_FLIP at (0, 1) it passed at 4.716e-03; leaving out the src/mobilellm/config.py part brought 0.584 back. The runs do not isolate which overwrite did the damage. Here the y1 sums failed when project.run and keys.run wrote banks 5 and 6 between rest_begin and rest_end, and held when those sections came before rest_begin or used other banks.

Read before the verdict: src/common/stream.py:1-75, src/common/arena.py:1-75, src/common/exchange.py:1-64, src/qwenmoe/layer.py:1-52, src/qwenmoe/config.py:1-45, src/mobilellm/project.py:1-62, src/mobilellm/keys.py:1-45, src/qwenmoe/down.py:1-50, lib/concourse/open_sends.py:590-669, lib/concourse/tile.py:640-719.
